# Will this change to a Trainium2 kernel pass its check?

The kernel runs 3 model parts in a row (ditl, santa, persimmon) on the 8 cores of one Trainium2 chip. It is written with Tile and Bass and kept as a source tree under src/, which a build step joins into one file. The check builds it, runs it in the instruction-level simulator with the race detector on, and compares the outputs with a reference. The source before the change passes.

## The change

~~~diff
--- a/src/ditl/layer.py
+++ b/src/ditl/layer.py
@@ -69,6 +69,7 @@
     load_next(env)
     ffn.up(env, m)
     weights.down(env, range(2, 8))
+    santa_weights.up(env, (0, 1, 2))
     ffn.down(env, m)
 def finish(env, cc, slot):
     m = env.ditl
--- a/src/persimmon/keys.py
+++ b/src/persimmon/keys.py
@@ -1,24 +1,19 @@
 from src.common.groups import Groups
-from src.common.section import section
 from src.common.types import BF16
-def unit(env, s, groups, n):
+def units(env, s, ns, banks):
     nc, c = env.nc, env.consts
-    pair = env.stream.get(f"c_k{n // 4}")[:, 2 * (n % 4) : 2 * (n % 4) + 2, :]
-    def matmuls(bank):
-        for i in range(8):
-            last = nc.tensor.transpose(bank.bitcast(BF16)[:, i * 128 : (i + 1) * 128], pair[:, i // 4, (i % 4) * 128 : (i % 4 + 1) * 128], c.ident[:])
-        return last
-    eng, up, copy = ((nc.vector, s.dve, nc.vector.tensor_copy), (nc.scalar, s.act, nc.scalar.copy))[n % 2 and n < 11]
-    groups.run(matmuls, (eng, up, lambda bank: [copy(pair.rearrange("p g f -> p (g f)"), bank.bitcast(BF16))]))
-def free(env, s, ns, banks):
-    kr = [env.stream.get(f"c_k{n // 4}") for n in ns]
-    s.free(s.pe, env.consts.ident, *kr)
-    for up in (s.dve, s.act):
-        s.free(up, *kr, *env.arena.banks(*banks))
-def turn(env, m, ns, which, banks):
-    with section(env, "c_keys", which) as s:
-        groups = Groups(env, s, banks)
-        for n in ns:
-            unit(env, s, groups, n)
-        free(env, s, ns[::4], banks)
+    groups = Groups(env, s, banks)
+    for n in ns:
+        kr = env.stream.get(f"c_k{n // 4}")
+        pair = kr[:, 2 * (n % 4) : 2 * (n % 4) + 2, :]
+        def matmuls(bank):
+            for i in range(8):
+                last = nc.tensor.transpose(bank.bitcast(BF16)[:, i * 128 : (i + 1) * 128], pair[:, i // 4, (i % 4) * 128 : (i % 4 + 1) * 128], c.ident[:])
+            return last
+        eng, up, copy = ((nc.vector, s.dve, nc.vector.tensor_copy), (nc.scalar, s.act, nc.scalar.copy))[n % 2 and n < 11]
+        bank = env.arena.psum[groups.banks[groups.at % len(banks)]]
+        groups.run(matmuls, (eng, up, lambda bank: [copy(pair.rearrange("p g f -> p (g f)"), bank.bitcast(BF16))]))
+        s.free(up, kr, bank)
+        s.free(s.pe, kr)
+    s.free(s.pe, c.ident)
 
--- a/src/persimmon/layer.py
+++ b/src/persimmon/layer.py
@@ -1,5 +1,4 @@
 from src.common import consts, exchange
-from src.common.groups import Groups
 from src.persimmon import keys, ln, out, plan, prepare, proj, scores, softmax, values, weights
 from src.persimmon import rotate as turns
 def load(env):
@@ -8,16 +7,9 @@
 def coefficients(env):
     prepare.coefficients(env, env.persimmon)
     consts.ready_pool(env)
-def turn_keys(env, ns, which, banks=(6, 7, 4, 5)):
-    keys.turn(env, env.persimmon, ns, which, banks)
-def turn_first_keys(env):
-    groups = []
-    def step(s, n):
-        groups or groups.append(Groups(env, s, (4, 5)))
-        keys.unit(env, s, groups[0], n)
-        if n == 3:
-            keys.free(env, s, [n], (4, 5))
-    return step
+def turn_keys(env):
+    units = iter(range(12))
+    return lambda s, n, banks: keys.units(env, s, [next(units) for _ in range(n)], banks)
 def load_projection(env, i):
     weights.projection(env, i)
 def load_values(env, js):
--- a/src/persimmon/weights.py
+++ b/src/persimmon/weights.py
@@ -1,14 +1,14 @@
 def keys(env, js):
     w = env.ins["persimmon_k_past"].rearrange("b h s d -> (b h s d)").rearrange("(g p f) -> p g f", p=128, f=512)
     for j in js:
-        env.stream.load(f"c_k{j}", [128, 8, 512], lambda t, j=j: [(t[:], w[:, 8 * j : 8 * j + 8, :])], slot=12 + j)
+        env.stream.load(f"c_k{j}", [128, 8, 512], lambda t, j=j: [(t[:], w[:, 8 * j : 8 * j + 8, :])], slot=(6, 12, 7)[j])
 def values(env, js):
     w = env.ins["persimmon_v_past"].rearrange("b h s d -> (b h s d)").rearrange("(g p f) -> p g f", p=128, f=512)
     for j in js:
-        env.stream.load(f"c_v{j}", [128, 8, 512], lambda t, j=j: [(t[:], w[:, 8 * j : 8 * j + 8, :])], slot=(8, 0, 1)[j])
+        env.stream.load(f"c_v{j}", [128, 8, 512], lambda t, j=j: [(t[:], w[:, 8 * j : 8 * j + 8, :])], slot=(8, 4, 5)[j])
 def projection(env, i):
     n = "qkv"[i]
     env.stream.load(f"c_w{n}", [128, 16, 256], lambda t: [(t[:], env.ins[f"persimmon_w_{n}"].rearrange("(p k) c -> p k c", k=16))], slot=9 + i)
 def out(env):
-    env.stream.load("c_o", [128, 16, 256], lambda t: [(t[:], env.ins["persimmon_w_o"].rearrange("(k p) c -> p k c", p=128))], slot=10)
+    env.stream.load("c_o", [128, 16, 256], lambda t: [(t[:], env.ins["persimmon_w_o"].rearrange("(k p) c -> p k c", p=128))], slot=13)
 
--- a/src/santa/layer.py
+++ b/src/santa/layer.py
@@ -14,7 +14,6 @@
     env.pack_b.turn(nc, env.arena.bank(3), env.consts.ident)
     fold.bias(env, m)
     weights.out(env)
-    persimmon_weights.keys(env, (1, 2))
 def give(cc, slot, m, g, t):
     exchange.scatter(cc, slot, getattr(m, f"zo{g}{t}")[:], getattr(m, f"po{g}{t}")[:], "R (S i) f -> S (R i) f", i=16)
 def attention_half(env):
@@ -34,14 +33,15 @@
         out.load(env, m)
         persimmon.load(env)
         env.stream.behind(m.xt1)
-        weights.up(env, range(4))
-        persimmon.turn_keys(env, range(4, 12), 0)
+        weights.up(env, (3,))
+        warm.up(env, 20, 3)
         qkv.first(env, m)
         products = out.Products(env, m)
         attention.early(env, m, products)
         for t in range(3):
             give(cc, 3 + t, m, 0, t)
         qkv.later(env, m)
+        warm.up(env, 6, 3, 2)
         sums(env, 0, 0, (6, 7))
         attention.late(env, m, products, second(env, 0))
         share(env, cc, 9, 0)
@@ -79,25 +79,24 @@
         share(env, cc, 0, 1)
         stream.sent(m.h21a, m.h21b)
         persimmon.coefficients(env)
-        persimmon_weights.keys(env, (0,))
+        persimmon_weights.keys(env, range(3))
+        for i in range(3):
+            persimmon.load_projection(env, i)
         ffn.up(env, m, 0, 3, b_up)
         stream.pause()
+        persimmon.load_values(env, (0,))
         ditl.finish(env, cc, 2)
+        keys = persimmon.turn_keys(env)
         for part in range(4):
-            ffn.up(env, m, 1, part, b_up)
+            ffn.up(env, m, 1, part, b_up, (lambda s: keys(s, 2, (6, 7))) if part else None)
             stream.pause()
-            if part < 3:
-                persimmon.load_projection(env, part)
-            else:
-                persimmon.load_values(env, (0,))
-            if part in (1, 2):
-                out.add_bias(env, m, part - 1, 6, 2)
-        down(env, cc, 3, 1, 2, 0, persimmon.turn_first_keys(env))
+            (lambda: persimmon.load_values(env, (1,)), lambda: persimmon.load_values(env, (2,)), lambda: persimmon.load_output(env), lambda: None)[part]()
+            if part in (0, 1):
+                out.add_bias(env, m, part, 2, 2)
+        down(env, cc, 3, 1, 2, 0, lambda s, n: keys(s, 1, (4, 5)))
         ditl.store(env, 0, 1)
-        persimmon.load_values(env, (1,))
-        down(env, cc, 4, 1, 0, 1, lambda s, n: ffn.add_up(env, m, s, 1, 2, 4, per.work) if n == 2 else None)
+        down(env, cc, 4, 1, 0, 1, lambda s, n: (lambda: keys(s, 1, (2, 3)), lambda: keys(s, 1, (2, 3)), lambda: ffn.add_up(env, m, s, 1, 2, 4, per.work), lambda: None)[n]())
         ditl.store(env, 2, 3)
-        persimmon.load_values(env, (2,))
         down(env, cc, 5, 1, 1, 0, persimmon.norm(env), [lambda: persimmon.share(env, cc, 6)])
         ditl.store(env, 4, 5, 6, 7)
         ffn.sums(env, m, 1, 0, 2, 4)
@@ -127,7 +126,6 @@
         persimmon.rotate(env)
         exchange.switch(env, persimmon.share_rows(env, cc, 0), *(to_core_0(env, cc, 1 + t, 1, t) for t in (2, 0, 1)))
         store(env, 5, 3, 4)
-        persimmon.load_output(env)
         down(env, cc, 5, 0, 1, 0, persimmon.score(env))
         persimmon.base(env)
         persimmon.maxima(env)
--- a/src/santa/plan.py
+++ b/src/santa/plan.py
@@ -1,7 +1,7 @@
 from src.common.types import BF16, F32, KB
 A = 4 * KB
 T = A + 196 * KB
-SLOTS = [A + (100 + 8 * i) * KB for i in range(12)]
+SLOTS = [A + (100 + 8 * i if i < 12 else 8 * i - 20) * KB for i in range(15)]
 ROWS = lambda at: ([128, 2048], BF16, at)
 TABLE = {
     "wf": ([128, 8, 512], BF16, A + 44 * KB),
@@ -33,7 +33,7 @@
     "mix1": ([128, 2, 384], BF16, A + 2 * KB),
     "pairs32": ([128, 128], F32, A + 27 * KB),
     "pairs16": ([128, 128], BF16, A + 27 * KB + 512),
-    "po00": ROWS(SLOTS[5]), "po01": ROWS(SLOTS[5] + 4 * KB), "po02": ROWS(SLOTS[6]),
+    "po00": ROWS(SLOTS[12]), "po01": ROWS(SLOTS[12] + 4 * KB), "po02": ROWS(SLOTS[6]),
     "po10": ROWS(SLOTS[6] + 4 * KB), "po11": ROWS(SLOTS[9]), "po12": ROWS(SLOTS[9] + 4 * KB),
     "zo00": ROWS(SLOTS[10]), "zo01": ROWS(SLOTS[10] + 4 * KB), "zo02": ROWS(SLOTS[11]),
     "zo10": ROWS(SLOTS[11] + 4 * KB), "zo11": ROWS(SLOTS[8]), "zo12": ROWS(SLOTS[8] + 4 * KB),
@@ -52,6 +52,6 @@
     **{f"part0{t}": ROWS(A + (52 + 4 * t) * KB) for t in range(3)},
     **{f"z{t}": ROWS(A + (64 + 4 * t) * KB) for t in range(3)},
     **{f"y1{t}": ([128, 1024], BF16, A + (10, 24, 0)[t] * KB) for t in range(3)},
-    **{f"y0{t}": ([128, 1024], BF16, SLOTS[3] + 2 * t * KB) for t in range(3)},
+    **{f"y0{t}": ([128, 1024], BF16, SLOTS[14] + 2 * t * KB) for t in range(3)},
 }
 
--- a/src/santa/weights.py
+++ b/src/santa/weights.py
@@ -7,8 +7,8 @@
     env.stream.load("b_o", [128, 2, 2048], lambda t: [(t[:], tiled(env.ins["santa_w_o"], 0, 2))], slot=7)
 def up(env, js):
     for j in js:
-        env.stream.load(f"b_up{j}", [128, 16, 256], lambda t, j=j: [(t[:], tiled(env.ins["santa_w_up"], 0, 16, (256 * j, 256 * j + 256)))], slot=j)
+        env.stream.load(f"b_up{j}", [128, 16, 256], lambda t, j=j: [(t[:], tiled(env.ins["santa_w_up"], 0, 16, (256 * j, 256 * j + 256)))], slot=(4, 5, 13, 14)[j])
 def down(env, js):
     for j in js:
-        env.stream.load(f"b_down{j}", [128, 2, 2048], lambda t, j=j: [(t[:], tiled(env.ins["santa_w_down"], 2 * j, 2))], slot=4 + j)
+        env.stream.load(f"b_down{j}", [128, 2, 2048], lambda t, j=j: [(t[:], tiled(env.ins["santa_w_down"], 2 * j, 2))], slot=j)
 
~~~

## Review

The change moves weight slots, key turning and several po and y0 tiles. Which order of loads, sections and frees does src/santa/layer.py set around the changed lines, from line 80 to the end of the file?

~~~text
$ cat -n src/santa/layer.py | sed -n '80,150p'
80	        stream.sent(m.h21a, m.h21b)
81	        persimmon.coefficients(env)
82	        persimmon_weights.keys(env, (0,))
83	        ffn.up(env, m, 0, 3, b_up)
84	        stream.pause()
85	        ditl.finish(env, cc, 2)
86	        for part in range(4):
87	            ffn.up(env, m, 1, part, b_up)
88	            stream.pause()
89	            if part < 3:
90	                persimmon.load_projection(env, part)
91	            else:
92	                persimmon.load_values(env, (0,))
93	            if part in (1, 2):
94	                out.add_bias(env, m, part - 1, 6, 2)
95	        down(env, cc, 3, 1, 2, 0, persimmon.turn_first_keys(env))
96	        ditl.store(env, 0, 1)
97	        persimmon.load_values(env, (1,))
98	        down(env, cc, 4, 1, 0, 1, lambda s, n: ffn.add_up(env, m, s, 1, 2, 4, per.work) if n == 2 else None)
99	        ditl.store(env, 2, 3)
100	        persimmon.load_values(env, (2,))
101	        down(env, cc, 5, 1, 1, 0, persimmon.norm(env), [lambda: persimmon.share(env, cc, 6)])
102	        ditl.store(env, 4, 5, 6, 7)
103	        ffn.sums(env, m, 1, 0, 2, 4)
104	        ffn.sums(env, m, 1, 1, 2, 2)
105	def down(env, cc, slot, g, t, which, between=None, ahead=()):
106	    m = env.santa
107	    part = ffn.down(env, m, g, t, which, between)
108	    for f in ahead:
109	        f()
110	    exchange.scatter(cc, slot, getattr(m, f"z{t}")[:], part[:], "R (S i) f -> S (R i) f", i=16)
111	    env.stream.sent(part)
112	def to_core_0(env, cc, slot, g, t):
113	    y, rows = getattr(env.santa, f"y{g}{t}"), (slice(16 * t + 64 * h, 16 * t + 64 * h + 16) for h in range(2))
114	    whole = env.y1[3 * g + t]
115	    return exchange.to_core_0(cc, slot, [([whole[h, r] for r in range(8)], y[at, :]) for h, at in enumerate(rows)], [whole[:, :, :, :]])
116	def store(env, *tiles):
117	    for tile in tiles:
118	        with exchange.on_core_0(env):
119	            rows = env.outs[1][128 * tile : 128 * tile + 128, :]
120	            for h in range(2):
121	                env.nc.sync.dma_start(out=rows[:, 1024 * h : 1024 * h + 1024].rearrange("(r i) f -> r i f", i=16), in_=env.y1[tile][h])
122	def down_half(env):
123	    tc, m, c, stream = env.tc, env.santa, env.persimmon, env.stream
124	    landing = [c.xr[:], c.mixes[:], c.ys[:], m.z0[:], m.z1[:], m.z2[:]] + [y[:, :, :, :] for y in env.y1]
125	    with tc.collective(replica_groups=ALL, shared_outs=landing, sems=12) as cc:
126	        down(env, cc, 4, 0, 0, 1, persimmon.project(env))
127	        persimmon.rotate(env)
128	        exchange.switch(env, persimmon.share_rows(env, cc, 0), *(to_core_0(env, cc, 1 + t, 1, t) for t in (2, 0, 1)))
129	        store(env, 5, 3, 4)
130	        persimmon.load_output(env)
131	        down(env, cc, 5, 0, 1, 0, persimmon.score(env))
132	        persimmon.base(env)
133	        persimmon.maxima(env)
134	        ffn.sums(env, m, 0, 0, 2, 4)
135	        exchange.switch(env, to_core_0(env, cc, 6, 0, 0))
136	        down(env, cc, 7, 0, 2, 1, persimmon.weigh(env))
137	        persimmon.weigh_rest(env)
138	        persimmon.mix(env, cc, 8)
139	        store(env, 0)
140	        ffn.sums(env, m, 0, 1, 2, 4)
141	        ffn.sums(env, m, 0, 2, 1, 4, go=True)
142	        last = persimmon.output(env, cc, 11)
143	        exchange.switch(env, to_core_0(env, cc, 9, 0, 1), to_core_0(env, cc, 10, 0, 2), last)
144	        stream.pause()
145	        store(env, 1)
146	        stream.close()
147	        store(env, 2)
148	        persimmon.finish(env)
~~~

Lines 80 to 148 of src/santa/layer.py showed the order around the changed calls of ffn.up and down. How do ffn.up and ffn.down in src/santa/ffn.py call the extra work, and with which banks and waits?

~~~text
$ cat -n src/santa/ffn.py | sed -n '1,80p'
1	from src.common.groups import Groups
2	from src.common.section import section
3	from src.common.types import ACT, ADD
4	from src.santa import config as cfg
5	FIRST, SECOND = [*range(0, 5), *range(8, 13)], [*range(5, 8), *range(13, 16)]
6	def moving(m, g, k):
7	    a, b = tokens(m, g)
8	    return a[:, :, FIRST.index(k), :] if k in FIRST else b[:, :, SECOND.index(k), :]
9	def tokens(m, g):
10	    return ((m.h2s0a, m.h2s0b), (m.h2s1a, m.h2s1b))[g]
11	def weights(env, n, k):
12	    return env.stream.get(f"b_up{n // 2}")[:, k, n % 2 * 128 : n % 2 * 128 + 128]
13	def up_first(env, m, bias):
14	    nc, a = env.nc, env.arena
15	    with section(env, "b_up0", 0) as s:
16	        for ks in (FIRST, SECOND):
17	            for n in range(4):
18	                for k in ks:
19	                    last = nc.tensor.matmul(a.bank(4 + n)[:, 0:384], weights(env, n, k), moving(m, 0, k), start=k == FIRST[0], stop=k == SECOND[-1])
20	                if ks is SECOND:
21	                    nc.scalar.wait_ge(s.pe.sem, s.pe.up(last))
22	                    s.act.up(gelu(env, m, s, 0, n, a.bank(4 + n), bias))
23	                    s.free(s.act, *a.banks(4 + n))
24	                    if n % 2:
25	                        s.free(s.act, getattr(m, f"hid0{n // 2}"))
26	        env.stream.go(nc.tensor)
27	        s.free(s.pe, *tokens(m, 0), *(env.stream.get(f"b_up{j}") for j in range(2)))
28	        s.free(s.act, m.cols)
29	def gelu(env, m, s, g, n, bank, bias):
30	    out = getattr(m, f"hid{g}{n // 2}")[:, n % 2, :].rearrange("p (t s i) -> p s t i", t=3, s=8)
31	    return env.nc.scalar.activation(out, bank[:, 0:384].rearrange("p (s t i) -> p s t i", s=8, t=3), ACT.Gelu_apprx_tanh, bias=m.cols[:, bias + n : bias + n + 1])
32	def up(env, m, g, part, bias, between=None):
33	    nc, a = env.nc, env.arena
34	    with section(env, f"b_up{g}{part}", part % 2) as s:
35	        groups = Groups(env, s, (4, 5))
36	        for n in (2 * part, 2 * part + 1):
37	            def matmuls(bank):
38	                for k in range(cfg.KT):
39	                    last = nc.tensor.matmul(bank[:, 0:384], weights(env, n, k), moving(m, g, k), start=k == 0, stop=k == cfg.KT - 1)
40	                return last
41	            groups.run(matmuls, (nc.scalar, s.act, lambda bank: [gelu(env, m, s, g, n, bank, bias)]))
42	            s.free(s.act, a.psum[4 + n % 2])
43	            if between and n % 2 == 0:
44	                between(s)
45	        if g == 0 and part == 3:
46	            nc.scalar.preload_act_table(ACT.Exp)
47	        env.stream.go(nc.tensor)
48	        s.free(s.pe, *tokens(m, g), env.stream.get(f"b_up{part}"))
49	        s.free(s.act, getattr(m, f"hid{g}{part}"), m.cols)
50	def down(env, m, g, t, which, between=None):
51	    nc, a, hids, part = env.nc, env.arena, [getattr(m, f"hid{g}{i}") for i in range(4)], getattr(m, f"part{g}{t}")
52	    ws = [env.stream.get(f"b_down{j}") for j in range(4)]
53	    with section(env, f"b_down{g}{t}", which) as s:
54	        groups = Groups(env, s, (6, 7))
55	        for nb in range(4):
56	            cols = slice(nb * 512, (nb + 1) * 512)
57	            def matmuls(bank):
58	                for k in range(cfg.HID):
59	                    last = nc.tensor.matmul(bank, hids[k // 2][:, k % 2, t * 128 : (t + 1) * 128], ws[k // 2][:, k % 2, cols], start=k == 0, stop=k == cfg.HID - 1)
60	                return last
61	            groups.run(matmuls, (nc.scalar, s.act, lambda bank: [nc.scalar.copy(part[:, cols], bank)]))
62	            s.free(s.act, a.psum[6 + nb % 2])
63	            out = s.act.n
64	            if between:
65	                between(s, nb)
66	        env.stream.go(nc.tensor)
67	        s.free(s.pe, *hids, *ws)
68	        s.free(s.act, part, at=out)
69	    return part
70	def add_up(env, m, s, g, t, b, stats=None, go=False):
71	    nc, a, z, y, x1 = env.nc, env.arena, getattr(m, f"z{t}"), getattr(m, f"y{g}{t}"), (m.x10, m.x11)[g]
72	    for pair in range(2):
73	        ps, cols = a.bank(b + pair), slice(512 * pair, 512 * pair + 512)
74	        for h in range(2):
75	            at = 512 * (pair + 2 * h)
76	            last = nc.tensor.matmul(ps[64 * h : 64 * h + 64], env.consts.fold[:, 48 * t : 48 * t + 64], z[:, at : at + 512], start=True, stop=True)
77	        if go and pair:
78	            env.stream.go(nc.tensor)
79	        nc.vector.wait_ge(s.pe.sem, s.pe.up(last))
80	        n = s.dve.up(nc.vector.tensor_tensor(out=y[:, cols], in0=ps, in1=x1[:, cols], op=ADD))
~~~

Lines 1 to 80 of src/santa/ffn.py showed that up and down free their weights on s.pe after the groups, with between called inside the section after the first group of up and after every group of down. What do free, up and the done map of a section do in src/common/section.py?

~~~text
$ cat -n src/common/section.py | sed -n '1,50p'
1	from contextlib import contextmanager
2	ENGINES = ("pe", "act", "dve", "pool", "sp")
3	class Count:
4	    def __init__(self, sem):
5	        self.sem, self.n = sem, 0
6	    def up(self, inst, by=1):
7	        inst.then_inc(self.sem, by)
8	        self.n += by
9	        return self.n
10	class Section:
11	    def __init__(self, sems, done):
12	        self.done = done
13	        for name, sem in zip(ENGINES, sems):
14	            setattr(self, name, Count(sem))
15	    def free(self, count, *tensors, at=None):
16	        self.done.setdefault((count.sem, count.n if at is None else at), []).extend(t[:] for t in tensors)
17	@contextmanager
18	def section(env, name, which=0):
19	    done = {}
20	    s = Section(env.sems[which], done)
21	    with env.tc.tile_critical(name=name, done=done):
22	        yield s
23	        for e in ENGINES:
24	            c = getattr(s, e)
25	            if c.n:
26	                done.setdefault((c.sem, c.n), [])
~~~

Lines 1 to 26 of src/common/section.py showed that free records tensors under the count of one semaphore of the section and that env.sems[which] gives a section its semaphores. How does src/common/groups.py pick a bank, wait for its reader and increment the counts?

~~~text
$ cat -n src/common/groups.py | sed -n '1,40p'
1	class Groups:
2	    def __init__(self, env, s, banks):
3	        self.env, self.s, self.banks, self.at = env, s, banks, 0
4	        self.freed = {b: None for b in banks}
5	    def run(self, matmuls, *outs):
6	        b = self.banks[self.at % len(self.banks)]
7	        self.at += 1
8	        for count, n in self.freed[b] or ():
9	            self.env.nc.tensor.wait_ge(count.sem, n)
10	        bank = self.env.arena.bank(b)
11	        n = self.s.pe.up(matmuls(bank))
12	        self.freed[b] = []
13	        for engine, count, f in outs:
14	            engine.wait_ge(self.s.pe.sem, n)
15	            for inst in f(bank):
16	                count.up(inst)
17	            self.freed[b].append((count, count.n))
18	        return bank
~~~

Lines 5 to 18 of src/common/groups.py showed that run takes its waits for a bank's readers from the freed map of its Groups object; keys.units of the change makes a new Groups at each call. That opens hazard 1: repeated units on bank 4 in down(3) and bank 2 in down(4). Hazard 2: shared bytes of slots 4 to 7 and 12 to 14. Line 21 of src/common/section.py opens one critical block per section. What do the docs say about tile_critical, its done map and ordering inside it?

~~~text
$ grep -rnE 'tile_critical|alloc_sbuf_tensor_at' docs
(library or docs, not printed)
~~~

The grep pointed to docs/trainium-docs/programming-models/02-tile.md lines 118 to 160 for critical sections; its line 118 says that Tile adds no waits between the instructions of a body. What are the rules of done, aliases, semaphore reuse and the several counts for one tensor?

~~~text
$ cat -n docs/trainium-docs/programming-models/02-tile.md | sed -n '112,176p'
(library or docs, not printed)
~~~

Lines 118, 147, 153, 154 and 169 of docs/trainium-docs/programming-models/02-tile.md say of sections with done= that Tile orders accesses to aliases (tensors that alloc_sbuf_tensor_at placed on shared bytes under different names) in ordinary code and across a section's borders, that a tile listed under more than one key counts as done once each of those values is reached, and that the kernel itself has to order the instructions of a body against each other; that leaves hazard 1 to the code. For hazard 2, what stands in src/ditl/layer.py before and after the added load of santa up parts 0 to 2?

~~~text
$ cat -n src/ditl/layer.py | sed -n '28,90p'
28	    landing = [m.z0[:], m.z1[:], m.xs0[:], m.xs1[:], m.mixes[:]]
29	    with tc.collective(replica_groups=ALL, shared_outs=landing, sems=5) as cc:
30	        pack = start(env)
31	        c = consts.build(env)
32	        mod.silu(env, m)
33	        ln.first(env, m)
34	        exchange.gather(cc, 0, m.z0[:], m.part0[:], "R i f -> S R (i f)")
35	        exchange.gather(cc, 1, m.xs0[:], m.xt0[:], "R p k i -> S p R k i")
36	        exchange.gather(cc, 2, m.xs1[:], m.xt1[:], "R p k i -> S p R k i")
37	        consts.build_rest(env)
38	        qkv.prepare(env, m)
39	        qkv.fold(env, m, 1)
40	        pack.turn(nc, env.arena.bank(7), c.ident)
41	        pack.out(nc, m.bmod[:], "b_mod", "b_up")
42	        consts.build_sums(env)
43	        warm.up(env, 6, 5)
44	        qkv.first(env, m)
45	        attention.early(env, m)
46	        qkv.second(env, m)
47	        env.stream.behind(m.xt0, m.xt1)
48	        weights.mod(env, 1)
49	        weights.out(env)
50	        weights.up(env, range(0, 6))
51	        attention.run(env, m)
52	        exchange.gather(cc, 3, m.z1[:], m.part1[:], "R i f -> S R (i f)")
53	        for g, mix in enumerate((m.mix0, m.mix1)):
54	            exchange.scatter(cc, 4, m.mixes[:, :, g, :], mix[:], "R p (S i) -> S p R i", wait=g == 1, acquire=m.mixes[:])
55	        mod.gate(env, m, 0, 0)
56	        mod.columns(env, m, 1)
57	        warm.up(env, 13, 7, 0)
58	def feed_forward_half(env, load_next):
59	    m = env.ditl
60	    out.run(env, m)
61	    mod.gate(env, m, 1, 0)
62	    warm.up(env, 3, 7, 0)
63	    out.norm_second(env, m)
64	    warm.up(env, 4, 7)
65	    env.stream.behind(m.mix0, m.mix1)
66	    weights.up(env, (6, 7))
67	    weights.down(env, (0, 1))
68	    santa_weights.projections(env)
69	    load_next(env)
70	    ffn.up(env, m)
71	    weights.down(env, range(2, 8))
72	    ffn.down(env, m)
73	def finish(env, cc, slot):
74	    m = env.ditl
75	    exchange.switch(env, exchange.to_core_0(cc, slot, [([env.y0_all[r] for r in range(8)], m.y[:])], [env.y0_all[:, :, :]]))
76	def store(env, *tiles):
77	    for tile in tiles:
78	        p = tokens.partition(tile)
79	        with exchange.on_core_0(env):
80	            rows = env.outs[0][128 * tile : 128 * tile + 128, :].rearrange("(r i) f -> r i f", i=16)
81	            env.nc.sync.dma_start(out=rows, in_=env.y0_all[:, p : p + 16, :])
~~~

Lines 65 to 72 of src/ditl/layer.py load a_up parts 6 and 7 and a_down 0 and 1, then call santa_weights.projections and load_next, and load a_down 2 to 7 after ffn.up; the added load stands before ffn.down, so a slot that still holds a_down would be at risk. Which slots do a_down, a_up, a_out and a_mod use in src/ditl/weights.py?

~~~text
$ cat -n src/ditl/weights.py | sed -n '1,30p'
1	from src.common.weights import tiled
2	def mod(env, part):
3	    cols = (slice(0, 2048), slice(2048, 6144))[part]
4	    env.stream.load(f"a_mod{part}", [128, cols.stop - cols.start], lambda t: [(t[:], env.ins["ditl_w_mod"][:, cols])], slot=(0, 6)[part])
5	def rows(env, name, slots, js=None):
6	    for j in js if js is not None else range(len(slots)):
7	        env.stream.load(f"a_{name}{j}", [128, 4, 1024], lambda t, j=j: [(t[:], tiled(env.ins[f"ditl_w_{name}"], 4 * j, 4))], slot=slots[j])
8	def qkv(env):
9	    env.stream.load("a_qkv", [128, 3, 8, 128], lambda t: [(t[:, i], env.ins[f"ditl_w_{n}"].rearrange("(p k) c -> p k c", k=8)) for i, n in enumerate("qkv")], slot=2)
10	def out(env):
11	    rows(env, "o", (8, 9))
12	def up(env, js):
13	    for j in js:
14	        part = (512 * j, 512 * j + 512)
15	        env.stream.load(f"a_up{j}", [128, 8, 512], lambda t, part=part: [(t[:], tiled(env.ins["ditl_w_up"], 0, 8, part))], slot=(10, 11, 0, 1, 2, 3, 4, 5)[j])
16	def down(env, js):
17	    rows(env, "down", (7, 6, 10, 11, 0, 1, 2, 3), js)
~~~

Lines 10 to 17 of src/ditl/weights.py put a_down on slots 7, 6, 10, 11, 0, 1, 2, 3 and a_up 6 and 7 on slots 4 and 5, so no a_down tile sits on slot 4, 5 or 13. Slots 12 to 14 sit from 80 KB up, as plan.py of the change computes. Which tiles does src/ditl/plan.py place from 80 KB to 104 KB, where they lie?

~~~text
$ cat -n src/ditl/plan.py | sed -n '1,70p'
1	from src.common.types import BF16, F32, KB
2	A = 4 * KB
3	TABLE = {
4	    "x": ([128, 1024], BF16, A),
5	    "x1": ([128, 1024], F32, A + 2 * KB),
6	    "xn": ([128, 1024], BF16, A + 6 * KB),
7	    "work": ([128, 64], F32, A + 8 * KB),
8	    "own": ([128, 32], F32, A + 8 * KB + 256),
9	    "cond": ([1, 128], BF16, A + 40 * KB),
10	    "th": ([1, 128], F32, A + 41 * KB),
11	    "srow": ([1, 128], BF16, A + 42 * KB),
12	    "sc": ([128, 1], BF16, A + 8 * KB + 448),
13	    "cols": ([128, 48], F32, A + 8 * KB + 480),
14	    "bmod": ([128, 80], F32, A + 8 * KB + 672),
15	    "rows": ([80, 128], BF16, A + 9 * KB + 32),
16	    "part0": ([16, 128], BF16, A + 9 * KB + 288),
17	    "part1": ([32, 128], BF16, A + 9 * KB + 544),
18	    "y": ([128, 1024], BF16, A + 10 * KB),
19	    "pt": ([128, 2, 8, 512], BF16, A + 12 * KB),
20	    "xs0": ([128, 8, 8, 64], BF16, A + 12 * KB),
21	    "xs1": ([128, 8, 8, 64], BF16, A + 20 * KB),
22	    **{f"hid{i}": ([128, 8, 128], BF16, A + (28 + 2 * i) * KB) for i in range(4)},
23	    "wf": ([128, 3, 8, 128], BF16, A + 28 * KB),
24	    **{f"xt{g}": ([128, 8, 64], BF16, A + (34 + g) * KB) for g in range(2)},
25	    "sh": ([128, 8], BF16, A + 36 * KB),
26	    "bm1": ([128, 2, 8], BF16, A + 36 * KB + 32),
27	    "qkb": ([128, 2], F32, A + 36 * KB + 64),
28	    "b3": ([1, 3, 128], BF16, A + 36 * KB + 128),
29	    "vrow": ([1, 128], BF16, A + 36 * KB + 896),
30	    "brow": ([128, 1024], BF16, A + 76 * KB),
31	    "q": ([128, 2, 2, 8, 64], BF16, A + 44 * KB),
32	    "k": ([128, 2, 2, 8, 64], BF16, A + 48 * KB),
33	    "v": ([128, 8, 2, 65], BF16, A + 52 * KB),
34	    "mw": ([128, 4, 128], BF16, A + 54 * KB + 256),
35	    "mixq": ([128, 8, 128], BF16, A + 55 * KB + 256),
36	    "rec": ([128, 4, 4], F32, A + 57 * KB + 256),
37	    "mx": ([128, 2, 4], F32, A + 57 * KB + 320),
38	    "mix0": ([128, 512], BF16, A + 58 * KB),
39	    "mix1": ([128, 512], BF16, A + 59 * KB),
40	    "mixes": ([128, 8, 2, 64], BF16, A + 60 * KB),
41	    "h2": ([128, 8, 128], BF16, A + 62 * KB),
42	    "gate0": ([128, 1024], F32, A + 68 * KB),
43	    "gate1": ([128, 1024], F32, A + 72 * KB),
44	    "tmp": ([128, 1024], F32, A + 80 * KB),
45	    "z0": ([8, 2048], BF16, A + 84 * KB),
46	    "z1": ([8, 4096], BF16, A + 88 * KB),
47	    "bgate": ([1, 2, 1024], BF16, A + 96 * KB),
48	}
~~~

Lines 30 and 44 to 47 of src/ditl/plan.py put brow and tmp on bytes of slot 12, z0 on slot 13, z1 on slots 13 and 14 and bgate on slot 14, so the new load of b_up2 on slot 13 shares bytes with z0 and z1. Where in src/ditl are these five tiles used?

~~~text
$ grep -rnE 'm\.(z0|z1|bgate|brow|tmp)\b|load_next|early\(|"z\{|f"z' src
src/ditl/layer.py:21:    bias.load(nc.sync, m.brow, [env.ins[name][:] for name in ("ditl_b_o", "ditl_b_down")])
src/ditl/layer.py:28:    landing = [m.z0[:], m.z1[:], m.xs0[:], m.xs1[:], m.mixes[:]]
src/ditl/layer.py:34:        exchange.gather(cc, 0, m.z0[:], m.part0[:], "R i f -> S R (i f)")
src/ditl/layer.py:45:        attention.early(env, m)
src/ditl/layer.py:52:        exchange.gather(cc, 3, m.z1[:], m.part1[:], "R i f -> S R (i f)")
src/ditl/layer.py:58:def feed_forward_half(env, load_next):
src/ditl/layer.py:69:    load_next(env)
src/ditl/mod.py:11:        env.nc.sync.dma_start(out=m.bgate[:, g, :], in_=env.ins["ditl_b_mod"][first : first + 1024].unsqueeze(0))
src/ditl/mod.py:36:            last = nc.tensor.matmul(ps[:, 8 * h + k : 8 * h + k + 1], m.z0[:, 1024 * h + k : 1024 * h + 1024 : 8], c.ones[0:8, 0:1], start=True, stop=True)
src/ditl/mod.py:41:    nc, c, n, z = env.nc, env.consts, TILES[1], m.z1
src/ditl/mod.py:59:            nc.tensor.matmul(bank, c.ones[0:8, :], m.z1[:, cols], start=True, stop=False)
src/ditl/mod.py:60:            n = s.pe.up(nc.tensor.matmul(bank, c.ones[0:1, :], m.bgate[:, g, half * 512 : (half + 1) * 512], start=False, stop=True))
src/ditl/mod.py:63:        s.free(s.pe, m.z1, m.bgate, c.ones, *a.banks(4, 5))
src/ditl/attention.py:61:def early(env, m):
src/ditl/ffn.py:40:            bias.start(nc, banks[i], c.ones, m.brow, 1, cols)
src/ditl/ffn.py:53:        s.free(s.pe, *hidden(m), m.brow, c.ones, *(env.stream.get(f"a_down{j}") for j in (6, 7)))
src/ditl/ffn.py:54:        s.free(s.dve, m.tmp, m.x1, m.gate1, m.y, work, *a.banks(0, 5))
src/ditl/qkv.py:40:        s.free(s.pe, w, m.z0, m.sh, m.b3, c.ones, *a.banks(6))
src/ditl/out.py:9:    n = s.dve.up(nc.vector.tensor_tensor(out=m.tmp[:, cols], in0=bank, in1=gate[:, cols], op=MUL))
src/ditl/out.py:11:    n = s.dve.up(nc.vector.tensor_tensor(out=out[:, cols], in0=m.tmp[:, cols], in1=x[:, cols], op=ADD))
src/ditl/out.py:20:            bias.start(nc, bank, c.ones, m.brow, 0, cols)
src/ditl/out.py:26:        s.free(s.pe, *ws, m.mixes, m.brow, c.ones)
src/ditl/out.py:27:        s.free(s.dve, m.tmp, m.x, m.x1, m.gate0, m.work, *a.banks(0, 6))
src/schedule.py:6:    santa.early(env)
src/santa/layer.py:12:def early(env):
src/santa/layer.py:19:    exchange.scatter(cc, slot, getattr(m, f"zo{g}{t}")[:], getattr(m, f"po{g}{t}")[:], "R (S i) f -> S (R i) f", i=16)
src/santa/layer.py:22:    landing = [m.xs0[:], m.xs1[:], m.kvs[:], m.h2s0a[:], m.h2s0b[:]] + [getattr(m, f"zo{g}{t}")[:] for g in range(2) for t in range(3)]
src/santa/layer.py:41:        attention.early(env, m, products)
src/santa/layer.py:71:    landing = [t[:] for t in ffn.tokens(m, 1)] + [env.y0_all[:, :, :], m.z0[:], m.z1[:], m.z2[:], per.hs[:]]
src/santa/layer.py:110:    exchange.scatter(cc, slot, getattr(m, f"z{t}")[:], part[:], "R (S i) f -> S (R i) f", i=16)
src/santa/layer.py:124:    landing = [c.xr[:], c.mixes[:], c.ys[:], m.z0[:], m.z1[:], m.z2[:]] + [y[:, :, :, :] for y in env.y1]
src/santa/plan.py:53:    **{f"z{t}": ROWS(A + (64 + 4 * t) * KB) for t in range(3)},
src/santa/attention.py:93:def early(env, m, products):
src/santa/ffn.py:71:    nc, a, z, y, x1 = env.nc, env.arena, getattr(m, f"z{t}"), getattr(m, f"y{g}{t}"), (m.x10, m.x11)[g]
src/santa/out.py:6:    bias.load(env.nc.sync, m.brow, halves)
src/santa/out.py:40:        nc.tensor.matmul(ps[rows], c.ones[32 * h : 32 * h + 1, 0:48], m.brow[32 * h : 32 * h + 1, cols], start=False, stop=False, skip_group_check=True)
src/santa/out.py:41:    zs = [getattr(m, f"zo{g}{t}") for t in range(3)]
src/santa/out.py:50:    s.free(s.pe, m.pairs16, x, m.brow, c.ones, c.fold, *zs)
src/santa/out.py:62:                last = nc.tensor.matmul(a.bank(b)[64 * h : 64 * h + 64], c.ones[p, 0:64], m.brow[p, cols], start=True, stop=True)
src/santa/out.py:66:        s.free(s.pe, m.brow, c.ones)
~~~

The grep shows z0 and z1 read in src/ditl/mod.py and z0 freed in src/ditl/qkv.py; the calls into these two files in the listing of src/ditl/layer.py stand at lines 32 to 61, before the new load, while src/ditl/ffn.py lists tmp and brow, on slot 12. Where does src/schedule.py place santa.early and the santa halves, against the ditl calls?

~~~text
$ cat -n src/schedule.py | sed -n '1,30p'
1	from src.ditl import layer as ditl
2	from src.santa import layer as santa
3	def run(env):
4	    ditl.attention_half(env)
5	    ditl.feed_forward_half(env, santa.load)
6	    santa.early(env)
7	    santa.attention_half(env)
8	    santa.up_half(env)
9	    santa.down_half(env)
~~~

Lines 4 to 9 of src/schedule.py put santa.early and the three santa halves after ditl's ffn.down, so slot 12's tmp and brow are used before po00 is written. What do the docs say of the race detector: does it report pairs without a chain of waits, or pairs that overlap in time?

~~~text
$ grep -rnE '[Rr]ace detector|detect_race|race_detect|vector clock|happens.before' docs
(library or docs, not printed)
~~~

The grep pointed to docs/trainium-docs/memories/02-psum.md line 206, which says that the simulator's race detector reports accesses of two engines to the same bank and quadrant when nothing orders them, whatever their bytes. Hazard 1 thus needs a chain of waits. Hazard 1 likely fires: in down(3), units 6 to 9 take bank 4 in turn without a tensor-engine wait for the copy of the unit before. Which fault does the check of the changed kernel report?

## Verdict

1. The change spreads the key turning over sections of ffn.up and ffn.down, moves weight slots, and makes a new Groups at each keys.units call.
2. Slots: ditl/weights.py 10-17 keeps a_down off 4, 5 and 13. z0 and z1 (ditl/plan.py 45-46) are last read by calls before the added load; tmp and brow, on slot 12, before po00 (schedule.py 5-7). For sections with done=, Tile orders accesses to aliases, that is, tensors that alloc_sbuf_tensor_at placed on shared bytes under different names, in ordinary code and across a section's borders (02-tile.md 154), which likely covers po00 against c_k1.
3. Before, turn_first_keys kept one Groups through down, and freed (groups.py 8-9) made the tensor engine wait for the copy from a bank.
4. Now down(3) calls keys(s, 1, (4, 5)) after each group. Each new Groups has at 0 and freed None, so units 6 to 9 all take bank 4. Unit 6 is copied by vector; unit 7's transposes follow. Between them, the nb 1 matmuls take bank 7 with freed None. The waits at nb 2 and 3 name scalar counts 1 and 2; unit 7's copy is count 3.
5. Between the instructions of a body Tile adds no waits (02-tile.md 118). Units 10 and 11 repeat this on bank 2 in down(4). A copy's read and the next transposes' write are unordered: data race.

Forecast: data race.

## The check

~~~text
tile_stack_ditl_santa_persimmon.py: 50 modules, 2054 lines
E   concourse.bass_interp.WorkerRaceCondition: Worker process crashed during simulation: 1 (exit code 1), 2 (exit code 1), 3 (exit code 1), 4 (exit code 1), 5 (exit code 1), 6 (exit code 1), 7 (exit code 1), 8 (exit code 1)
E   Worker 1 raised bass_rust.PsumBankConflict: PSUM bank conflict (core 0): PE WRITE(bank4) and the earlier DVE READ(bank4) both use PSUM bank 4, partitions 0-31, and nothing orders them: the earlier instruction is DVE instruction #260 and engine PE is only synchronized with DVE instructions through #259. Two engines may not access one 2048-byte PSUM bank within the same 32-partition quadrant at the same time, reads included and whether or not their bytes overlap (here partitions 0-127 on DVE and 0-127 on PE): the bank is one single-ported RAM per partition and the hardware does not arbitrate. On trn2 the NEFF runs to completion and NRT reports TRAINIUM_NC_ERROR_TYPE_PSUM_COLLISION (NRT_EXEC_COMPLETED_WITH_ERR, code 1004), a colliding read can return corrupted data and a colliding Activation or DVE write is mostly dropped; measured for every pairing of a PE write, an Activation read or write and a DVE read or write in one block, clean across quadrants and across banks. Order the two with a semaphore wait, or put them on different banks. (neuron-cc's scheduler fences such pairs, in a
E   Prior Instruction I-3794 : DVE TensorCopy wait:S[pe0]>=82 out=[dt.bfloat16@timed_kernel/w_c_k1_3249_set+2048:[[4096, 128], [1, 1024]]] in=[dt.bfloat16@bank4_set:[[1024, 128], [1, 1024]]]  update:S[dve0]++1 layer=timed_kernel
E   Current Instruction I-3805 :  PE Matmult out=[dt.bfloat16@bank4_set:[[1024, 128], [1, 128]]] in=[dt.bfloat16@timed_kernel/const_ident_192_set:[[128, 128], [1, 128]], dt.bfloat16@timed_kernel/w_c_k1_3249_set+3072:[[4096, 128], [1, 128]]] start_tensor_calc=True stop_tensor_calc=True is_transpose=True tile_size=(128, 128) tile_position=(0, 0)  layer=timed_kernel
E   Prior READ AP: PhysicalAccessPattern(ap=[[1024, 128], [1, 1024]], offset=0, dtype=dt.bfloat16, dynamic_ap_info=None, memref='bank4', memsetref='bank4_set', shape_register=None, bass_ap=None)
E   Current WRITE AP: PhysicalAccessPattern(ap=[[1024, 128], [1, 128]], offset=0, dtype=dt.bfloat16, dynamic_ap_info=None, memref='bank4', memsetref='bank4_set', shape_register=None, bass_ap=None)
E   Prior Instruction Traceback:
E     File "test_sim_stack_ditl_santa_persimmon.py", line 1161, in test_tile_stack_ditl_santa_persimmon
E       _rtest()
E     File "test_sim_stack_ditl_santa_persimmon.py", line 867, in test_tile_stack_ditl_santa_persimmon
E       _ret = tile_stack_ditl_santa_persimmon_kernel(tc, ins, outs)
E     File "src/main.py:24, in tile_stack_ditl_santa_persimmon_kernel
E       schedule__run(env)
E     File "src/schedule.py:8, in schedule__run
E       santa_layer__up_half(env)
E     File "src/santa/layer.py:96, in santa_layer__up_half
E       santa_layer__down(env, cc, 3, 1, 2, 0, lambda s, n: keys(s, 1, (4, 5)))
E     File "src/santa/layer.py:106, in santa_layer__down
E       part = santa_ffn__down(env, m, g, t, which, between)
E     File "src/santa/ffn.py:65, in santa_ffn__down
E       between(s, nb)
E     File "src/santa/layer.py:96, in <lambda>
E       santa_layer__down(env, cc, 3, 1, 2, 0, lambda s, n: keys(s, 1, (4, 5)))
E     File "src/persimmon/layer.py:12, in <lambda>
E       return lambda s, n, banks: persimmon_keys__units(env, s, [next(units) for _ in range(n)], banks)
E     File "src/persimmon/keys.py:15, in persimmon_keys__units
E       groups.run(matmuls, (eng, up, lambda bank: [copy(pair.rearrange("p g f -> p (g f)"), bank.bitcast(common_types__BF16))]))
E     File "src/common/groups.py:15, in run
E       for inst in f(bank):
E     File "src/persimmon/keys.py:15, in <lambda>
E       groups.run(matmuls, (eng, up, lambda bank: [copy(pair.rearrange("p g f -> p (g f)"), bank.bitcast(common_types__BF16))]))
E   Current Instruction Traceback:
E     File "test_sim_stack_ditl_santa_persimmon.py", line 1161, in test_tile_stack_ditl_santa_persimmon
E       _rtest()
E     File "test_sim_stack_ditl_santa_persimmon.py", line 867, in test_tile_stack_ditl_santa_persimmon
E       _ret = tile_stack_ditl_santa_persimmon_kernel(tc, ins, outs)
E     File "src/main.py:24, in tile_stack_ditl_santa_persimmon_kernel
E       schedule__run(env)
E     File "src/schedule.py:8, in schedule__run
E       santa_layer__up_half(env)
...
E       n = self.s.pe.up(matmuls(bank))
E     File "src/persimmon/keys.py:11, in matmuls
E       last = nc.tensor.transpose(bank.bitcast(common_types__BF16)[:, i * 128 : (i + 1) * 128], pair[:, i // 4, (i % 4) * 128 : (i % 4 + 1) * 128], c.ident[:])
E   (The other workers' errors are in this exception's `raised`, and on stderr.)
1 failed
~~~

## Finding the cause

The check names a PE write and a DVE read on bank 4, reached from keys.units inside down(3), as hazard 1 had it. One possible patch lets the units' Groups outlast one call. What are the exact lines of the changed src/persimmon/keys.py where Groups is made and its banks are used?

~~~text
$ cat -n src/persimmon/keys.py | sed -n '1,20p'
1	from src.common.groups import Groups
2	from src.common.types import BF16
3	def units(env, s, ns, banks):
4	    nc, c = env.nc, env.consts
5	    groups = Groups(env, s, banks)
6	    for n in ns:
7	        kr = env.stream.get(f"c_k{n // 4}")
8	        pair = kr[:, 2 * (n % 4) : 2 * (n % 4) + 2, :]
9	        def matmuls(bank):
10	            for i in range(8):
11	                last = nc.tensor.transpose(bank.bitcast(BF16)[:, i * 128 : (i + 1) * 128], pair[:, i // 4, (i % 4) * 128 : (i % 4 + 1) * 128], c.ident[:])
12	            return last
13	        eng, up, copy = ((nc.vector, s.dve, nc.vector.tensor_copy), (nc.scalar, s.act, nc.scalar.copy))[n % 2 and n < 11]
14	        bank = env.arena.psum[groups.banks[groups.at % len(banks)]]
15	        groups.run(matmuls, (eng, up, lambda bank: [copy(pair.rearrange("p g f -> p (g f)"), bank.bitcast(BF16))]))
16	        s.free(up, kr, bank)
17	        s.free(s.pe, kr)
18	    s.free(s.pe, c.ident)
~~~

The message's traceback names src/persimmon/layer.py line 12 and src/persimmon/keys.py line 15 as the path to the bank 4 copy. Which lines of src/persimmon/layer.py hold turn_keys, and what could carry the freed map from one call to the next?

~~~text
$ cat -n src/persimmon/layer.py | sed -n '1,24p'
1	from src.common import consts, exchange
2	from src.persimmon import keys, ln, out, plan, prepare, proj, scores, softmax, values, weights
3	from src.persimmon import rotate as turns
4	def load(env):
5	    m = env.persimmon = env.arena.table("c", plan.TABLE)
6	    prepare.load(env, m)
7	def coefficients(env):
8	    prepare.coefficients(env, env.persimmon)
9	    consts.ready_pool(env)
10	def turn_keys(env):
11	    units = iter(range(12))
12	    return lambda s, n, banks: keys.units(env, s, [next(units) for _ in range(n)], banks)
13	def load_projection(env, i):
14	    weights.projection(env, i)
15	def load_values(env, js):
16	    weights.values(env, js)
17	def load_output(env):
18	    weights.out(env)
19	def norm(env):
20	    m, c = env.santa, env.persimmon
21	    steps = {0: lambda s: ln.level(env, c, s, m.y12, m.pairs32), 2: lambda s: ln.run(env, c, s)}
22	    return lambda s, n: steps[n](s) if n in steps else None
23	def share(env, cc, slot):
24	    exchange.gather(cc, slot, env.persimmon.hs[:], env.persimmon.h[:], "R p k i -> S p R k i")
~~~

Line 5 of src/persimmon/keys.py makes the Groups at each call, and lines 10 to 12 of src/persimmon/layer.py hold a closure that already keeps the unit iterator between calls, so it can also keep one Groups per section and bank pair. Does the changed kernel pass when later calls in a section reuse that Groups?

The message names a PE write of bank 4 by a transpose (I-3805) that nothing orders behind the DVE TensorCopy I-3794, which reads bank 4, in the call chain of down(3): PE is synchronized with DVE only through #259, while the copy is #260. Line 5 of src/persimmon/keys.py makes a new Groups at each call, and down(3) calls it with one unit after each of its four groups. Each time at is 0 and freed is None, so units 6 to 9 choose bank 4 and lines 8 and 9 of src/common/groups.py emit no wait. Units 10 and 11 do the same on bank 2 in down(4). The change set it off by dropping the Groups that turn_first_keys kept for the whole section.

~~~diff
--- a/src/persimmon/keys.py
+++ b/src/persimmon/keys.py
@@ -1,8 +1,8 @@
 from src.common.groups import Groups
 from src.common.types import BF16
-def units(env, s, ns, banks):
+def units(env, s, ns, banks, kept):
     nc, c = env.nc, env.consts
-    groups = Groups(env, s, banks)
+    groups = kept.setdefault((s, banks), Groups(env, s, banks))
     for n in ns:
         kr = env.stream.get(f"c_k{n // 4}")
         pair = kr[:, 2 * (n % 4) : 2 * (n % 4) + 2, :]
--- a/src/persimmon/layer.py
+++ b/src/persimmon/layer.py
@@ -8,8 +8,8 @@
     prepare.coefficients(env, env.persimmon)
     consts.ready_pool(env)
 def turn_keys(env):
-    units = iter(range(12))
-    return lambda s, n, banks: keys.units(env, s, [next(units) for _ in range(n)], banks)
+    units, kept = iter(range(12)), {}
+    return lambda s, n, banks: keys.units(env, s, [next(units) for _ in range(n)], banks, kept)
 def load_projection(env, i):
     weights.projection(env, i)
 def load_values(env, js):
~~~

The kernel likely passes: units 6 to 9 alternate between banks 4 and 5, units 8 and 9 wait for the copies of units 6 and 7, and units 10 and 11 take banks 2 and 3. The bank 4 conflict should be gone; a later fault, which the stopped run could not show, remains possible.

~~~text
tile_stack_ditl_santa_persimmon.py: 50 modules, 2054 lines
Relative error of output 0 in the simulator: 2.409e-03
Relative error of output 1 in the simulator: 4.859e-03
Relative error of output 2 in the simulator: 5.126e-03
1 passed
~~~

The fix was run again with one part left out at a time (lines of the changed kernel):
- src/persimmon/keys.py:3: needed; without it: E   TypeError: persimmon_keys__units() takes 4 positional arguments but 5 were given
- src/persimmon/keys.py:5: needed; without it: E   concourse.bass_interp.WorkerRaceCondition: Worker process crashed during simulation: 1 (exit code 1), 2 (exit code 1), 3 (exit code 1), 4 (exit code 1), 5 (exit code 1), 6 (exit code 1), 7 (exit c
- src/persimmon/layer.py:11: needed; without it: E   TypeError: persimmon_keys__units() missing 1 required positional argument: 'kept'

## Why

In the changed src/persimmon/keys.py, units made a new Groups at each call, and down(3) called it with one unit after each of its four groups. Each new object started with at 0 and freed None, so unit 7 took bank 4 again and src/common/groups.py lines 8-9 emitted no wait for unit 6's copy. The check reported PsumBankConflict: PE's transpose into bank 4 was unordered with the earlier DVE read. Keeping one Groups per section and bank pair passed; without keys.py line 5 of that patch a WorkerRaceCondition came back. That line restores both the wait and the alternation of banks, which the runs do not separate.

In these runs, key units of one section that shared a Groups object across calls passed, while a fresh object per call in down(3) raced.

Read before the verdict: src/santa/layer.py:80-150, src/santa/ffn.py:1-80, src/common/section.py:1-50, src/common/groups.py:1-40, docs/trainium-docs/programming-models/02-tile.md:112-176, src/ditl/layer.py:28-90, src/ditl/weights.py:1-30, src/ditl/plan.py:1-70, src/schedule.py:1-30.
